# Will this change to a Trainium2 kernel pass its check?

The kernel runs 3 model parts in a row (llama1b, internvit, internlm) on the 8 cores of one Trainium2 chip. It is written with Tile and Bass and kept as a source tree under src/, which a build step joins into one file. The check builds it, runs it in the instruction-level simulator with the race detector on, and compares the outputs with a reference. The source before the change passes.

## The change

~~~diff
--- a/src/common/attention.py
+++ b/src/common/attention.py
@@ -1,19 +1,17 @@
-from src.common.arena import Banks
 from src.common.base import ACT, ALU, BF16, F32, P, X, blocks
 from src.common.flip import flip
 class Attention:
-    def __init__(self, k, prefix, heads, tiles, q, key, v, put, causal):
-        self.kit, self.prefix, self.heads, self.tiles, self.q, self.k, self.v, self.put, self.causal = k, prefix, heads, tiles, q, key, v, put, causal
-    def banks(self, s, wide, flips, av):
-        arena = self.kit.arena
-        self.s, self.flips, self.av = Banks(arena, "s", s[0], s[1], wide), Banks(arena, "pT", *flips), Banks(arena, "av", *av)
-        self.wide = wide * 512
+    def __init__(self, k, prefix, heads, tiles, q, key, v, put, causal, banks):
+        self.kit, self.prefix, self.heads, self.tiles, self.q, self.k, self.v, self.put, self.causal, self.banks = k, prefix, heads, tiles, q, key, v, put, causal, banks
+    def bank(self, item, which, shape, dtype=F32):
+        of = self.banks(item["i"])[which]
+        return self.kit.arena.bank(of[item["n"] % len(of)], shape, dtype, ("s", "pT", "av")[which])
     def keys(self, i):
         return (i + 1) * P if self.causal else self.tiles * P
     def score(self, item):
         kit, i, h = self.kit, item["i"], item["h"]
         nc, mm, c, q, keys = kit.nc, kit.nc.tensor.matmul, kit.consts, self.q(h, i), self.keys(i)
-        s, full = self.s.get([P, self.wide]), keys - P if self.causal else keys
+        s, full = self.bank(item, 0, [P, -(-keys // 512) * 512]), keys - P if self.causal else keys
         for a, n in blocks(full, 512):
             mm(s[:, a : a + n], lhsT=q, rhs=self.k(h, a, a + n), start=True, stop=True)
         if self.causal:
@@ -25,7 +23,7 @@
         nc.scalar.activation(out=item["p"][:], in_=s[:, :keys], func=ACT.Exp, bias=top, accum_out=total)
     def turn(self, item):
         kit, keys = self.kit, self.keys(item["i"])
-        ps = self.flips.get([P, keys], BF16)
+        ps = self.bank(item, 1, [P, keys], BF16)
         for a, _ in blocks(keys, P):
             flip(kit, ps[:, a : a + P], item["p"][:, a : a + P])
         item["pT"] = kit.arena.get(self.prefix + ".pT", [P, keys], BF16)
@@ -41,7 +39,7 @@
         av = item["av"][:].rearrange("p (h e) -> p h e", h=n)
         kit.nc.vector.tensor_tensor(out=item["mix"][:], in0=av, in1=stat[:, 1, :n].unsqueeze(2).to_broadcast([P, n, 64]), op=ALU.mult)
     def finish(self, item):
-        ps = self.flips.get([P, self.heads // 2, P], BF16)
+        ps = self.bank(item, 1, [P, self.heads // 2, P], BF16)
         for a in range(self.heads // 2):
             flip(self.kit, ps[:, a, :], item["mix"][:, 2 * a : 2 * a + 2, :].rearrange("p h e -> p (h e)"))
         self.put(item["i"], ps)
@@ -52,7 +50,7 @@
             if n < len(todo):
                 i, h = todo[n]
                 if h == 0:
-                    shared = dict(stat=self.kit.arena.get(self.prefix + ".stat", [P, 2, 4], F32), av=self.av.get([P, self.heads * 64]))
+                    shared = dict(stat=self.kit.arena.get(self.prefix + ".stat", [P, 2, 4], F32), av=self.bank(dict(i=i, n=i), 2, [P, self.heads * 64]))
                 items.append(dict(i=i, h=h, n=n, **shared))
                 self.score(items[n])
             if 1 <= n <= len(todo):
--- a/src/common/consts.py
+++ b/src/common/consts.py
@@ -10,7 +10,7 @@
 PLAN = [
     ("c.ident", 256, 1, "load", "end"), ("c.mask", 256, 1, "load", "l.attn1"), ("c.perm", 256, 1, "load", "l.attn0"), ("c.small", 64, 8, "load", "end"),
     ("c.bn", 48, 2, "load", "end"), ("c.rows", 256, 1, "load", "l.attn0"), ("c.vecs", 4 * N_ROWS, 1, "load", "end"), ("c.identf", 512, 1, "load", "l.attn0"),
-    ("c.onesf", 512, 1, "load", "l.attn0"), ("c.pair", 512, 1, "load", "l.up0"), ("c.pick", 2 * PICK, 1, "load", "end"), ("c.half", 32, 1, "load", "end"),
+    ("c.onesf", 512, 1, "load", "l.attn0"), ("c.pair", 512, 1, "load", "l.up0"), ("c.pick", 2 * PICK, 1, "load", "end"), ("c.half", 32, 1, "load", "end"), ("c.row", 256, 1, "load", "end"),
 ]
 class Consts:
     def __init__(self, k):
@@ -23,6 +23,9 @@
         make_identity(nc, self.identf[:])
         nc.vector.memset(self.onesf[:], 1.0)
         make_causal_mask(nc, self.mask[:], mask_val=-1e30)
+        self.first_row = arena.get("c.row", [P, P], BF16)
+        nc.vector.memset(self.first_row[:], 0.0)
+        nc.vector.memset(self.first_row[0:1, :], 1.0)
     def fetch_vectors(self, k):
         self.rows, self.at, r = k.arena.get("c.rows", [N_ROWS, P], BF16), {}, 0
         for name, n in ROWS:
--- a/src/common/stream.py
+++ b/src/common/stream.py
@@ -1,9 +1,17 @@
 from src.common.base import BF16, P
+RING = 24
+class Stream:
+    def __init__(self, tc):
+        self.tc, self.n = tc, 0
+        self.sems = [tc.alloc_semaphore(f"weights{i}") for i in range(RING)]
+    def start(self, tile, dst, src):
+        sem, self.n = self.sems[self.n % RING], self.n + 1
+        with self.tc.tile_critical(name=f"load{self.n}", done={(sem, 16): [tile]}):
+            self.tc.nc.sync.dma_start(out=dst, in_=src).then_inc(sem, 16)
 def load(k, s, loads):
     for name, buffer, source, tiles, cols, step in loads:
         w = k.arena.get(buffer, [P, tiles, cols], BF16)
         setattr(s, name, w)
         for f in range(0, tiles, step):
-            src = k.ins[source][f * P : (f + step) * P, :].rearrange("(k p) f -> p k f", p=P)
-            k.nc.sync.dma_start(out=w[:, f : f + step, :], in_=src)
+            k.stream.start(w, w[:, f : f + step, :], k.ins[source][f * P : (f + step) * P, :].rearrange("(k p) f -> p k f", p=P))
 
--- a/src/internvit/attend.py
+++ b/src/internvit/attend.py
@@ -12,19 +12,20 @@
         at += owners * w
     return out
 def start(k, s):
-    nc, arena, half = k.nc, k.arena, lambda h: slice(h * 64, h * 64 + 64)
+    nc, arena = k.nc, k.arena
     s.mixT = [arena.get("v.mixT", [P, CORES, 64], BF16) for _ in range(2)]
     s.mixA = [arena.get("v.mixA", [P, CORES, 64], BF16) for _ in range(2)]
     for mix in s.mixT:
         nc.gpsimd.memset(mix[:], 0.0)
+def run(k, s):
+    nc, half = k.nc, lambda h: slice(h * 64, h * 64 + 64)
     def put(i, ps):
         for at, width, owners, r, row in pieces(i):
             dst = s.mixT[0 if i < 2 else 1][:, r : r + owners, row : row + width]
             nc.scalar.copy(dst, ps[:, 0, at : at + owners * width].rearrange("p (r m) -> p r m", r=owners))
-    s.attention = Attention(k, "v", HEADS, TILES, lambda h, i: s.q[half(h), i * P : (i + 1) * P], lambda h, a, b: s.k[half(h), a:b], lambda h, j: s.v[:, j, half(h)], put, False)
-    s.attention.banks((0, 4), 2, (4, 1), (5, 1))
-def run(s, group):
-    return s.attention.run(range(2) if group == 0 else range(2, TILES))
+    banks = lambda i: ((0, 2), (4,), (5,))
+    q = lambda h, i: s.q[:, i * P : (i + 1) * P]
+    return Attention(k, "v", HEADS, TILES, q, lambda h, a, b: s.k[:, h, a:b], lambda h, j: s.v[:, j, half(h)], put, False, banks).run(range(TILES))
 def send(x, s, group):
     x.scatter((s.mixA[group][:], s.mixT[group][:], "R p S m -> S p R m"))
 
--- a/src/internvit/down.py
+++ b/src/internvit/down.py
@@ -1,4 +1,4 @@
-from src.common.base import ALU, BF16, P
+from src.common.base import ALU, BF16, F32, P
 from src.common.matmul import chain, links
 from src.internvit.config import D, KH, TILES
 ROWS = {1: (0, 0, 32), 2: (0, 32, 64), 3: (1, 64, 128)}
@@ -16,13 +16,15 @@
     return slice(tiles[0] - 1, tiles[-1])
 def send(x, s, tiles):
     x.scatter((s.recv[:, part(tiles), :], s.send[:, part(tiles), :], "R (S i) j f -> S (R i) j f"))
-def total(k, s, base, tiles, banks):
+def total(k, s, tiles, banks):
     nc = k.nc
     half, a, b = ROWS[tiles[0]]
     rows, at = slice(a, b), 64 * half
     for n in range(2):
         ps, cols = banks.get([P, 512]), slice(n * 512, (n + 1) * 512)
-        chain(k, ps[at : at + 64, :], ((k.consts.picker(j % 3), s.recv[:, j - 1, cols]) for j in tiles), at=at)
-        nc.vector.tensor_tensor(out=s.x1[rows, cols], in0=ps[rows, :], in1=s.ls_m[rows, cols], op=ALU.mult)
-        nc.vector.tensor_tensor(out=s.y[rows, cols], in0=s.x1[rows, cols], in1=base[rows, cols], op=ALU.add)
+        pairs = [(k.consts.picker(j % 3), s.recv[:, j - 1, cols]) for j in tiles] + [(k.consts.first_row[:, :64], s.b_down[:, cols])]
+        chain(k, ps[at : at + 64, :], pairs, at=at)
+        t = k.arena.get("v.t", [P, 512], F32)
+        nc.vector.tensor_tensor(out=t[rows, :], in0=ps[rows, :], in1=s.ls_m[rows, cols], op=ALU.mult)
+        nc.vector.tensor_tensor(out=s.y[rows, cols], in0=t[rows, :], in1=s.x1[rows, cols], op=ALU.add)
 
--- a/src/internvit/norm.py
+++ b/src/internvit/norm.py
@@ -1,5 +1,5 @@
 from src.common import norms
-from src.common.base import ALU, BF16, F32, P
+from src.common.base import BF16, P
 from src.common.flip import flip_row, put
 from src.internvit.config import COUNT, D, EPS, KD, OWN, ROW
 def half(group):
@@ -18,11 +18,4 @@
         put(k, hT[:, f, :], ps[:, f, own], vec(gain, f), vec(bias, f), "scalar" if f % 3 == 2 else "vector")
     x.gather((s.hA[group][:], hT[:], "R p k m -> S p k (R m)"))
     yield
-def base(k, buffer, src, bias, scale):
-    out = k.arena.get(buffer, [P, D], F32)
-    for group in range(2):
-        rows = half(group)
-        k.nc.gpsimd.tensor_tensor(out=out[rows, :], in0=bias[rows, :], in1=scale[rows, :], op=ALU.mult)
-        k.nc.gpsimd.tensor_tensor(out=out[rows, :], in0=out[rows, :], in1=src[rows, :], op=ALU.add)
-    return out
 
--- a/src/internvit/oproj.py
+++ b/src/internvit/oproj.py
@@ -4,12 +4,13 @@
 from src.internvit.norm import half
 def start(k, s):
     s.x1 = k.arena.get("v.x1", [P, D], F32)
-def run(k, s, group, base, bank):
+def run(k, s, group, x, bank):
     nc, rows = k.nc, half(group)
     for n in range(2):
         ps, cols = k.arena.bank(bank + n, [P, 512], name="o"), slice(n * 512, (n + 1) * 512)
-        yield from links(k, ps[rows, :], ((s.mixA[group][:, f, :], s.w_o[:, f, cols]) for f in range(KD)), at=64 * group)
+        pairs = [(s.mixA[group][:, f, :], s.w_o[:, f, cols]) for f in range(KD)] + [(k.consts.first_row[:, :64], s.b_o[:, cols])]
+        yield from links(k, ps[rows, :], pairs, at=64 * group)
         nc.vector.tensor_tensor(out=s.x1[rows, cols], in0=ps[rows, :], in1=s.ls_a[rows, cols], op=ALU.mult)
-        nc.vector.tensor_tensor(out=s.x1[rows, cols], in0=s.x1[rows, cols], in1=base[rows, cols], op=ALU.add)
+        nc.vector.tensor_tensor(out=s.x1[rows, cols], in0=s.x1[rows, cols], in1=x[rows, cols], op=ALU.add)
     yield
 
--- a/src/internvit/plan.py
+++ b/src/internvit/plan.py
@@ -2,9 +2,9 @@
 PLAN = [
     ("v.w_q", KD * 256, 1, "l.up1", "v.qkv"), ("v.w_k", KD * 256, 1, "l.up1", "v.qkv"), ("v.w_v", KD * 256, 1, "l.up1", "v.qkv"),
     ("v.w_o", KD * D * 2, 1, "l.up1", "v.oproj"), ("v.w_up", KD * HID * 2, 1, "l.down1", "v.up"), ("v.w_down", KH * D * 2, 1, "l.down1", "v.down"),
-    ("v.rows_a", D * 2, 2, "v.qkv", "v.oproj"), ("v.rows_m", D * 2, 2, "v.attn", "v.down"), ("v.b_v", 256, 1, "l.up1", "v.qkv"), ("v.base_a", D * 4, 1, "v.attn", "v.oproj"), ("v.base_m", D * 4, 1, "v.up", "v.down"),
+    ("v.rows_a", D * 2, 2, "v.qkv", "v.oproj"), ("v.rows_m", D * 2, 2, "v.attn", "v.down"), ("v.b_v", 256, 1, "l.up1", "v.qkv"), ("v.t", 2048, 2, "v.up", "v.down"),
     ("v.h", D * 2, 2, "l.up1", "v.up"), ("v.hT", KD * 96, 2, "l.up1", "v.up"), ("v.hA0", KD * 512, 1, "l.up1", "v.up"), ("v.hA1", KD * 768, 1, "l.up1", "v.up"),
-    ("v.bq", 8, 1, "l.down1", "v.qkv"), ("v.q", N * 2, 1, "l.down1", "v.attn"), ("v.k", N * 2, 1, "l.down1", "v.attn"), ("v.v", TILES * 256, 1, "l.down1", "v.attn"),
+    ("v.bq", 8, 1, "l.down1", "v.qkv"), ("v.q", N * 2, 1, "l.down1", "v.attn"), ("v.k", N * 4, 1, "l.down1", "v.attn"), ("v.v", TILES * 256, 1, "l.down1", "v.attn"),
     ("v.p", N * 2, 3, "v.attn", "v.attn"), ("v.pT", N * 2, 3, "v.attn", "v.attn"), ("v.stat", 32, 4, "v.attn", "v.attn"), ("v.mix", 256, 2, "v.attn", "v.attn"),
     ("v.mixT", 8 * 128, 2, "v.attn", "v.oproj"), ("v.mixA", 8 * 128, 2, "v.attn", "v.oproj"),
     ("v.x1", D * 4, 1, "v.attn", "v.down"), ("v.hid", KH * N * 2, 1, "v.up", "v.down"),
--- a/src/internvit/qkv.py
+++ b/src/internvit/qkv.py
@@ -3,17 +3,24 @@
 from src.internvit.config import COUNT, FIRST, GROUP_TILES, KD, N, TILES
 def start(k, s):
     arena = k.arena
-    s.q, s.k, s.v = arena.get("v.q", [P, N], BF16), arena.get("v.k", [P, N], BF16), arena.get("v.v", [P, TILES, P], BF16)
+    s.q, s.k, s.v = arena.get("v.q", [P, N], BF16), arena.get("v.k", [P, 2, N], BF16), arena.get("v.v", [P, TILES, P], BF16)
+    for h in range(2):
+        k.nc.gpsimd.memset(s.k[64 - 64 * h : 128 - 64 * h, h, :], 0.0)
     s.b_q = arena.get("v.bq", [P, 1], F32)
     k.nc.vector.tensor_scalar(out=s.b_q[:], in0=k.consts.vec("internvit_b_q"), scalar1=0.125, scalar2=None, op0=ALU.mult)
 def run(k, s, group, banks):
     nc, h, first, count = k.nc, s.hA[group], FIRST[group], COUNT[group]
-    for dst, w, scale, bias in ((s.q, s.w_q, 0.125, s.b_q[:]), (s.k, s.w_k, 1.0, k.consts.vec("internvit_b_k"))):
+    cols, every = slice(first, first + count), slice(0, P)
+    for dsts, w, scale, bias in (
+        ([(every, s.q[:, cols])], s.w_q, 0.125, s.b_q),
+        ([(rows, s.k[rows, h, cols]) for h, rows in enumerate((slice(0, 64), slice(64, P)))], s.w_k, 1.0, k.consts.vec("internvit_b_k")),
+    ):
         ps = banks.get([P, count])
         yield from links(k, ps[:], ((w[:, f, :], h[:, f, :]) for f in range(KD)))
-        nc.scalar.activation(out=dst[:, first : first + count], in_=ps[:], func=ACT.Identity, scale=scale, bias=bias)
+        for rows, dst in dsts:
+            nc.scalar.activation(out=dst, in_=ps[rows, :], func=ACT.Identity, scale=scale, bias=bias[rows, :])
     for t in range(GROUP_TILES[group]):
         ps = banks.get([P, P])
-        yield from links(k, ps[:], ((h[:, f, t * P : (t + 1) * P], s.w_v[:, f, :]) for f in range(KD)))
-        nc.vector.tensor_tensor(out=s.v[:, first // P + t, :], in0=ps[:], in1=s.b_v[:], op=ALU.add)
+        yield from links(k, ps[:], [(h[:, f, t * P : (t + 1) * P], s.w_v[:, f, :]) for f in range(KD)] + [(k.consts.first_row[:], s.b_v[:])])
+        nc.vector.tensor_copy(s.v[:, first // P + t, :], ps[:])
 
--- a/src/llama1b/attend.py
+++ b/src/llama1b/attend.py
@@ -3,24 +3,20 @@
 from src.common.base import BF16, CORES, P
 from src.llama1b.config import HALF, HEADS, TILES
 def start(k, s):
-    nc, arena, half = k.nc, k.arena, lambda h: slice(h % 2 * 64, h % 2 * 64 + 64)
+    nc, arena = k.nc, k.arena
     s.mixT = [arena.get("l.mixT", [P, 2, HALF], BF16) for _ in range(2)]
     s.mixO = [arena.get("l.mixO", [P, 2, CORES, owners.FOLD], BF16) for _ in range(2)]
     for mix in s.mixO:
         nc.gpsimd.memset(mix[:, :, :, owners.OWN :], 0.0)
+def run(k, s):
+    nc = k.nc
     def put(i, ps):
         dst = owners.tile_view(s.mixT[i // 3][:], 3)
         for a in range(2):
             nc.scalar.copy(dst[:, a, i % 3], ps[:, a, :].rearrange("p (r i) -> p r i", i=owners.RUN))
-    s.attention = Attention(
-        k, "l", HEADS, TILES, lambda h, i: s.q[i // 3][half(h), h // 2, i % 3 * P : (i % 3 + 1) * P], lambda h, a, b: s.k[half(h), a:b], lambda h, j: s.v[:, j, :], put, True
-    )
-def run(s, half):
-    if half == 0:
-        s.attention.banks((0, 2), 1, (2, 2), (4, 1))
-    else:
-        s.attention.banks((0, 4), 2, (4, 1), (5, 1))
-    return s.attention.run(range(3 * half, 3 * half + 3))
+    banks = lambda i: ((0, 2), (1, 3), (4,)) if i < 4 else ((0, 2), (4,), (5,))
+    q = lambda h, i: s.q[i // 3][:, h // 2, i % 3 * P : (i % 3 + 1) * P]
+    return Attention(k, "l", HEADS, TILES, q, lambda h, a, b: s.k[:, h % 2, a:b], lambda h, j: s.v[:, j, :], put, True, banks).run(range(TILES))
 def dst(s, half):
     return s.mixO[half][:, :, :, : owners.OWN]
 def send(x, s, half):
--- a/src/llama1b/load.py
+++ b/src/llama1b/load.py
@@ -7,13 +7,15 @@
     nc, arena = k.nc, k.arena
     s.x = [arena.get("l.x", [P, D], BF16) for _ in range(TILES)]
     for t in range(3):
-        nc.sync.dma_start(out=s.x[t][:], in_=k.ins["llama1b_x"][t * P : (t + 1) * P, :])
+        fetch_tile(k, s, t)
     raw, s.g_a = arena.get("l.g_raw", [P, KD], BF16), arena.get("l.g_a", [P, KD], F32)
     nc.scalar.dma_start(out=raw[:], in_=k.ins["llama1b_g_a"].rearrange("(p k) -> p k", k=KD))
     nc.vector.tensor_copy(s.g_a[:], raw[:])
 def fetch_rest(k, s):
     for t in range(3, TILES):
-        k.nc.sync.dma_start(out=s.x[t][:], in_=k.ins["llama1b_x"][t * P : (t + 1) * P, :])
+        fetch_tile(k, s, t)
+def fetch_tile(k, s, t):
+    k.stream.start(s.x[t], s.x[t][:], k.ins["llama1b_x"][t * P : (t + 1) * P, :])
 def run(k, s):
     nc, arena = k.nc, k.arena
     banks, s.r = Banks(arena, "flip", 0, 5), arena.get("l.r", [P, 2, 8], F32)
--- a/src/llama1b/plan.py
+++ b/src/llama1b/plan.py
@@ -7,7 +7,7 @@
     ("l.xT0", KD * HALF * 2, 1, "load", "l.qkv"), ("l.xT1", KD * HALF * 2, 1, "load", "l.attn0"), ("l.diag", 512, 2, "load", "l.attn0"),
     ("l.trig", TILES * 64, 2, "load", "load"), ("l.trig4", TILES * 256, 2, "load", "load"), ("l.trigT", T * 2, 2, "load", "l.attn0"), ("l.trigR", HALF * 4, 2, "load", "l.attn0"),
     ("l.qb", HALF * 2, 2, "l.qkv", "l.attn0"), ("l.rot", HALF * 4, 4, "l.qkv", "l.attn0"),
-    ("l.q", 2 * HALF * 2, 2, "l.qkv", "l.attn1"), ("l.k", T * 2, 1, "l.qkv", "l.attn1"), ("l.v", TILES * 128, 1, "l.qkv", "l.attn1"),
+    ("l.q", 2 * HALF * 2, 2, "l.qkv", "l.attn1"), ("l.k", T * 4, 1, "l.qkv", "l.attn1"), ("l.v", TILES * 128, 1, "l.qkv", "l.attn1"),
     ("l.p", T * 2, 3, "l.attn0", "l.attn1"), ("l.pT", T * 2, 3, "l.attn0", "l.attn1"), ("l.stat", 32, 4, "l.attn0", "l.attn1"), ("l.mix", 512, 2, "l.attn0", "l.attn1"),
     ("l.mixT", 2 * HALF * 2, 2, "l.attn0", "l.attn1"), ("l.mixO", 2 * 8 * 64 * 2, 2, "l.attn0", "l.up0"), ("l.res", WIDE * 2, 2, "l.attn0", "l.up0"),
     ("l.x1", WIDE * 4, 2, "l.attn1", "v.oproj"), ("l.g_m", WIDE * 2, 2, "l.attn0", "l.up0"), ("l.h", WIDE * 2, 1, "l.attn1", "l.up0"), ("l.hT", KD * 48 * 2, 2, "l.attn1", "l.up0"),
--- a/src/llama1b/qkv.py
+++ b/src/llama1b/qkv.py
@@ -6,14 +6,17 @@
 def start(k, s):
     arena = k.arena
     s.q = [arena.get("l.q", [P, 2, HALF], BF16) for _ in range(2)]
-    s.k, s.v = arena.get("l.k", [P, T], BF16), arena.get("l.v", [P, TILES, 64], BF16)
+    s.k, s.v = arena.get("l.k", [P, 2, T], BF16), arena.get("l.v", [P, TILES, 64], BF16)
+    for h in range(2):
+        k.nc.gpsimd.memset(s.k[64 - 64 * h : 128 - 64 * h, h, :], 0.0)
     s.w_kk = arena.get("l.w_kk", [P, KD, 2, 64], BF16)
     k.nc.vector.tensor_copy(s.w_kk[:], s.w_k[:].unsqueeze(2).to_broadcast([P, KD, 2, 64]))
 def run(k, s, c, banks):
     nc, acc, swaps = k.nc, Banks(k.arena, "qkv", banks, 2), Banks(k.arena, "swap", banks + 2, 1)
     tables = rope.scaled(k, s, c)
-    parts = [(s.k[:, c * HALF : (c + 1) * HALF], lambda f: s.w_kk[:, f].rearrange("p a e -> p (a e)"), 1.0)]
-    parts += [(s.q[c][:, a, :], lambda f, a=a: s.w_q[:, f, a * P : (a + 1) * P], 0.125) for a in range(2)]
+    heads = [slice(0, 64), slice(64, P)]
+    parts = [([(rows, s.k[rows, h, c * HALF : (c + 1) * HALF]) for h, rows in enumerate(heads)], lambda f: s.w_kk[:, f].rearrange("p a e -> p (a e)"), 1.0)]
+    parts += [([(slice(0, P), s.q[c][:, a, :])], lambda f, a=a: s.w_q[:, f, a * P : (a + 1) * P], 0.125) for a in range(2)]
     open_turn = None
     for dst, w, scale in parts:
         ps = acc.get([P, HALF])
--- a/src/llama1b/rope.py
+++ b/src/llama1b/rope.py
@@ -5,7 +5,7 @@
     s.trig_raw = []
     for name in ("llama1b_cos", "llama1b_sin"):
         raw = k.arena.get("l.trig", [P, TILES, 32], BF16)
-        k.nc.scalar.dma_start(out=raw[:], in_=k.ins[name].rearrange("(t p) e -> p t e", p=P))
+        k.nc.scalar.dma_start(out=raw[:], in_=k.ins[name].rearrange("(p t) e -> p t e", t=TILES))
         s.trig_raw.append(raw)
 def tables(k, s):
     nc, arena, s.trig = k.nc, k.arena, []
@@ -15,7 +15,7 @@
         ps, flat = arena.bank(5 + n, [P, T], BF16, "trig"), arena.get("l.trigT", [P, T], BF16)
         for t in range(TILES):
             flip(k, ps[:, t * P : (t + 1) * P], four[:, t].rearrange("p a e -> p (a e)"))
-        nc.vector.tensor_copy(flat[:], ps[:])
+        nc.vector.tensor_copy(flat[:].rearrange("p (c t) -> p t c", t=TILES), ps[:].rearrange("p (t c) -> p t c", t=TILES))
         s.trig.append(flat)
     s.perm = arena.get("c.perm", [P, P], BF16)
     ident, view = (x[:].rearrange("p (h s e) -> p h s e", h=2, s=2) for x in (k.consts.ident, s.perm))
@@ -38,10 +38,11 @@
     k.nc.scalar.mul(flat[:], src, scale)
     k.nc.tensor.matmul(ps, lhsT=s.perm[:], rhs=flat[:], start=True, stop=True)
     return flat
-def turn(k, tables, dst, flat, ps):
+def turn(k, tables, dsts, flat, ps):
     (cos, sin), shape = tables, [P, HALF]
     a, b = k.arena.get("l.rot", shape, F32), k.arena.get("l.rot", shape, F32)
     k.nc.vector.tensor_tensor(out=a[:], in0=flat[:], in1=cos[:], op=ALU.mult)
     k.nc.vector.tensor_tensor(out=b[:], in0=ps, in1=sin[:], op=ALU.mult)
-    k.nc.vector.tensor_tensor(out=dst, in0=a[:], in1=b[:], op=ALU.add)
+    for rows, dst in dsts:
+        k.nc.vector.tensor_tensor(out=dst, in0=a[rows, :], in1=b[rows, :], op=ALU.add)
 
--- a/src/llama1b/weights.py
+++ b/src/llama1b/weights.py
@@ -4,7 +4,7 @@
 def qkv(k, s):
     for name, cols in (("w_k", 64), ("w_q", COLS), ("w_v", 64)):
         w = k.arena.get("l." + name, [P, KD, cols], BF16)
-        k.nc.sync.dma_start(out=w[:], in_=k.ins["llama1b_" + name].rearrange("(p k) f -> p k f", k=KD))
+        k.stream.start(w, w[:], k.ins["llama1b_" + name].rearrange("(p k) f -> p k f", k=KD))
         setattr(s, name, w)
 def o_and_up(k, s):
     stream.load(k, s, [("w_o", "l.w_o", "llama1b_w_o", KD, D, 2), ("w_gate", "l.w_gate", "llama1b_w_gate", KD, HID, 4), ("w_up", "l.w_up", "llama1b_w_up", KD, HID, 4)])
--- a/src/schedule.py
+++ b/src/schedule.py
@@ -5,6 +5,7 @@
 from src.common.arena import Arena, Banks
 from src.common.base import BF16, P
 from src.common.exchange import opened
+from src.common.stream import Stream
 from src.common.order import advance, drain, weave
 from src.internlm import down as m_down
 from src.internlm import norm as m_norm
@@ -23,7 +24,7 @@
 from src.llama1b import attend, down, load, oproj, plan, qkv, rope, up, weights
 from src.llama1b.config import WIDE, place
 ORDER = "load l.qkv l.attn0 l.attn1 l.up0 l.down0 l.up1 l.down1 v.qkv v.attn v.oproj v.up v.down m.up m.down end".split()
-IN_ORDER = {mybir.EngineType.PE, mybir.EngineType.Activation, mybir.EngineType.DVE, mybir.EngineType.Pool}
+IN_ORDER = {mybir.EngineType.PE, mybir.EngineType.Activation, mybir.EngineType.DVE, mybir.EngineType.Pool, mybir.EngineType.SP}
 def llama_attention(k, s):
     enter, s.hA, s.hid, s.x1, s.recv, s.send = k.arena.enter, [], [], [], {}, {}
     load.fetch(k, s)
@@ -40,15 +41,16 @@
     enter("l.attn0")
     weights.o_and_up(k, s)
     oproj.residual(k, s)
+    k.consts.vectors(k, 3)
     attend.start(k, s)
-    k.consts.vectors(k, 3)
+    attention = attend.run(k, s)
     with opened(k, [attend.dst(s, 0)]) as x:
-        weave(attend.run(s, 0), qkv.run(k, s, 1, 5), 6)
+        weave(attention, qkv.run(k, s, 1, 5), 8, 0, 12)
+        enter("l.attn1")
+        advance(attention, 3)
         attend.send(x, s, 0)
-    enter("l.attn1")
-    attention = attend.run(s, 1)
     with opened(k, oproj.landing(k, s, 0), 4) as x:
-        weave(attention, oproj.run(k, s, 0, x, 6), 4, 2, 11)
+        weave(attention, oproj.run(k, s, 0, x, 6), 5, 3, 11)
     with opened(k, [attend.dst(s, 1)]) as x:
         drain(attention)
         attend.send(x, s, 1)
@@ -101,13 +103,12 @@
     v_weights.rows(k, v, "v.rows_m", ("b_down", "ls_m"))
     v_attend.start(k, v)
     v_oproj.start(k, v)
-    base = v_norm.base(k, "v.base_a", x0, v.b_o, v.ls_a)
+    attention = v_attend.run(k, v)
     with opened(k, [v.mixA[0][:]]) as x:
-        drain(v_attend.run(v, 0))
+        advance(attention, 7)
         v_attend.send(x, v, 0)
-    attention = v_attend.run(v, 1)
     with opened(k, v_norm.landing(k, v, 0)) as x:
-        weave(attention, v_oproj.run(k, v, 0, base, 6), 3, 3, 9)
+        weave(attention, v_oproj.run(k, v, 0, x0, 6), 6, 3, 6)
         drain(v_norm.run(k, v, 0, v.x1, "internvit_g_m", "internvit_b_m", 6, x))
     with opened(k, [v.mixA[1][:]]) as x:
         drain(attention)
@@ -116,13 +117,12 @@
     m_weights.down(k, m)
     for half in range(2):
         down.total(k, s, half, 1, Banks(k.arena, "total", 0, 2))
-    drain(v_oproj.run(k, v, 1, base, 6))
+    drain(v_oproj.run(k, v, 1, x0, 6))
 def internvit_mlp(k, s, v, m):
     enter = k.arena.enter
     enter("v.up")
     v.hid = k.arena.get("v.hid", [P, KH, N], BF16)
     v_down.start(k, v)
-    base = v_norm.base(k, "v.base_m", v.x1, v.b_down, v.ls_m)
     banks, sums = Banks(k.arena, "up", 0, 4), Banks(k.arena, "sum", 4, 2)
     with opened(k, v_norm.landing(k, v, 1)) as x:
         weave(v_up.run(k, v, 0, banks), v_norm.run(k, v, 1, v.x1, "internvit_g_m", "internvit_b_m", 6, x), 0.15)
@@ -131,34 +131,34 @@
         v_down.send(x, v, [1])
     drain(v_up.run(k, v, 1, banks))
     with opened(k, m_norm.landing(k, m)) as x:
-        v_down.total(k, v, base, [1], sums)
+        v_down.total(k, v, [1], sums)
         weave(v_down.share(k, v, [2, 3, 4, 5], banks), m_norm.rows(k, m, v.y[:32, :], 6, x), 0.2)
     enter("v.down")
     m_norm.gain(k, m)
     with opened(k, [v.recv[:, 1:5, :]]) as x:
         v_down.send(x, v, [2, 3, 4, 5])
-    return base, sums
-def finish(k, s, v, m, base, sums):
+    return sums
+def finish(k, s, v, m, sums):
     y0, y1 = collect.Collector(k, "y0_whole", k.outs[0]), collect.Collector(k, "y1_whole", k.outs[1])
     y0.send([(s.y[b], place(h, b) * 64, 3 * h, 3, slice(b * WIDE, (b + 1) * WIDE)) for b in range(2) for h in range(2)])
-    y0.store()
-    v_down.total(k, v, base, [2], sums)
-    v_down.total(k, v, base, [3, 4, 5], sums)
+    v_down.total(k, v, [2], sums)
+    v_down.total(k, v, [3, 4, 5], sums)
     y1.send([(v.y, 16, 0, 2, slice(0, 1024)), (v.y, 64, 2, 3, slice(0, 1024))])
-    y1.store()
     k.arena.enter("m.up")
     drain(m_up.run(k, m))
+    y0.store()
+    y1.store()
     m_down.residual(k, m, y1.whole)
     k.arena.enter("m.down")
     m_down.run(k, m)
 def run(tc, ins, outs):
     with ExitStack() as stack:
-        k = SimpleNamespace(tc=tc, nc=tc.nc, ins=ins, outs=outs, exchanges=0)
+        k = SimpleNamespace(tc=tc, nc=tc.nc, ins=ins, outs=outs, exchanges=0, stream=Stream(tc))
         k.arena = Arena(tc, stack, consts.PLAN + plan.PLAN + v_plan.PLAN + m_plan.PLAN, ORDER)
         stack.enter_context(tc.manual_schedule(engines=IN_ORDER))
         s, v, m = SimpleNamespace(), SimpleNamespace(hA={}), SimpleNamespace()
         llama_attention(k, s)
         llama_mlp(k, s, v, m)
         internvit_attention(k, s, v, m)
-        finish(k, s, v, m, *internvit_mlp(k, s, v, m))
+        finish(k, s, v, m, internvit_mlp(k, s, v, m))
 
~~~

## Review

The change touches the weight stream, attention banks, padded key tiles and the collector order. How does the arena place SBUF buffers and PSUM banks?

~~~text
$ cat -n src/common/arena.py | sed -n '1,59p'
1	from random import Random
2	from src.common.base import F32, size_of
3	LIMIT = 207 * 1024
4	ALIGN = 64
5	BANK = 2048
6	def up(n):
7	    return -(-n // ALIGN) * ALIGN
8	def fit(rows, at):
9	    placed, where, top = [], {}, 0
10	    for name, size, copies, first, last in rows:
11	        total, a, b = up(size) * copies, at[first], at[last]
12	        offset = 0
13	        for lo, hi in sorted((o, o + n) for o, n, c, d in placed if not (d < a or b < c)):
14	            if offset + total <= lo:
15	                break
16	            offset = max(offset, hi)
17	        placed.append((offset, total, a, b))
18	        where[name] = (offset, up(size), copies)
19	        top = max(top, offset + total)
20	    return where, top
21	def pack(rows, order):
22	    at = {stage: i for i, stage in enumerate(order)}
23	    dice = Random(1)
24	    for n in range(2000):
25	        key = lambda r: -up(r[1]) * r[2] * (1 if n == 0 else dice.uniform(0.4, 1) * (1 + n % 3 * (at[r[4]] - at[r[3]])))
26	        where, top = fit(sorted(rows, key=key), at)
27	        if top <= LIMIT:
28	            return where
29	    live = {s: sum(up(r[1]) * r[2] for r in rows if at[r[3]] <= at[s] <= at[r[4]]) for s in order}
30	    raise AssertionError(f"the buffers do not fit; bytes live in each stage: {live}")
31	class Arena:
32	    def __init__(self, tc, stack, rows, order):
33	        self.where, self.order, self.now = pack(rows, order), order, 0
34	        self.life = {name: (order.index(first), order.index(last)) for name, _, _, first, last in rows}
35	        self.sbuf = stack.enter_context(tc.sbuf_pool(name="arena", bufs=1))
36	        self.psum = stack.enter_context(tc.psum_pool(name="banks", bufs=1))
37	        self.turn = {}
38	    def enter(self, stage):
39	        self.now = self.order.index(stage)
40	    def get(self, name, shape, dtype):
41	        first, last = self.life[name]
42	        assert first <= self.now <= last, f"{name} in stage {self.order[self.now]}"
43	        offset, size, copies = self.where[name]
44	        n = self.turn[name] = self.turn.get(name, -1) + 1
45	        free = size_of(dtype)
46	        for d in shape[1:]:
47	            free *= d
48	        assert free <= size, f"{name}: {free} > {size} bytes"
49	        return self.sbuf.tile(list(shape), dtype, offset=offset + n % copies * size, name=name.replace(".", "_"))
50	    def bank(self, first, shape, dtype=F32, name="bank"):
51	        return self.psum.tile(list(shape), dtype, offset=first * BANK, name=name)
52	class Banks:
53	    def __init__(self, arena, name, first, count, width=1):
54	        self.arena, self.name, self.width = arena, name, width
55	        self.starts, self.n = list(range(first, first + count, width)), 0
56	    def get(self, shape, dtype=F32):
57	        start = self.starts[self.n % len(self.starts)]
58	        self.n += 1
59	        return self.arena.bank(start, shape, dtype, self.name)
~~~

In which order does the old program issue loads, exchanges and attention, and which phases does it enter where?

~~~text
$ cat -n src/schedule.py | sed -n '1,80p'
1	from contextlib import ExitStack
2	from types import SimpleNamespace
3	from concourse import mybir
4	from src.common import collect, consts
5	from src.common.arena import Arena, Banks
6	from src.common.base import BF16, P
7	from src.common.exchange import opened
8	from src.common.order import advance, drain, weave
9	from src.internlm import down as m_down
10	from src.internlm import norm as m_norm
11	from src.internlm import plan as m_plan
12	from src.internlm import up as m_up
13	from src.internlm import weights as m_weights
14	from src.internvit import attend as v_attend
15	from src.internvit import down as v_down
16	from src.internvit import norm as v_norm
17	from src.internvit import oproj as v_oproj
18	from src.internvit import plan as v_plan
19	from src.internvit import qkv as v_qkv
20	from src.internvit import up as v_up
21	from src.internvit import weights as v_weights
22	from src.internvit.config import KH, N
23	from src.llama1b import attend, down, load, oproj, plan, qkv, rope, up, weights
24	from src.llama1b.config import WIDE, place
25	ORDER = "load l.qkv l.attn0 l.attn1 l.up0 l.down0 l.up1 l.down1 v.qkv v.attn v.oproj v.up v.down m.up m.down end".split()
26	IN_ORDER = {mybir.EngineType.PE, mybir.EngineType.Activation, mybir.EngineType.DVE, mybir.EngineType.Pool}
27	def llama_attention(k, s):
28	    enter, s.hA, s.hid, s.x1, s.recv, s.send = k.arena.enter, [], [], [], {}, {}
29	    load.fetch(k, s)
30	    weights.qkv(k, s)
31	    load.fetch_rest(k, s)
32	    rope.fetch(k, s)
33	    k.consts = consts.Consts(k)
34	    k.consts.fetch_vectors(k)
35	    drain(load.run(k, s))
36	    rope.tables(k, s)
37	    enter("l.qkv")
38	    qkv.start(k, s)
39	    drain(qkv.run(k, s, 0, 0))
40	    enter("l.attn0")
41	    weights.o_and_up(k, s)
42	    oproj.residual(k, s)
43	    attend.start(k, s)
44	    k.consts.vectors(k, 3)
45	    with opened(k, [attend.dst(s, 0)]) as x:
46	        weave(attend.run(s, 0), qkv.run(k, s, 1, 5), 6)
47	        attend.send(x, s, 0)
48	    enter("l.attn1")
49	    attention = attend.run(s, 1)
50	    with opened(k, oproj.landing(k, s, 0), 4) as x:
51	        weave(attention, oproj.run(k, s, 0, x, 6), 4, 2, 11)
52	    with opened(k, [attend.dst(s, 1)]) as x:
53	        drain(attention)
54	        attend.send(x, s, 1)
55	def llama_mlp(k, s, v, m):
56	    enter = k.arena.enter
57	    enter("l.up0")
58	    ups = up.run(k, s, 0)
59	    with opened(k, oproj.landing(k, s, 1), 4) as x:
60	        o = oproj.run(k, s, 1, x, 6)
61	        advance(o, 32)
62	        weave(ups, o, 0.1, 0, 60)
63	    enter("l.down0")
64	    weights.down(k, s)
65	    with opened(k, down.landing(k, s, 0, 0)) as x:
66	        drain(ups, down.share(k, s, 0, 0, Banks(k.arena, "y", 0, 4)))
67	        down.send(x, s, 0, 0)
68	    enter("l.up1")
69	    v_weights.attention(k, v)
70	    v_weights.b_v(k, v)
71	    s.y = [k.arena.get("l.y", [P, WIDE], BF16) for _ in range(2)]
72	    ups = up.run(k, s, 1)
73	    advance(ups, 80)
74	    with opened(k, v_norm.landing(k, v, 0)) as x:
75	        down.total(k, s, 0, 0, Banks(k.arena, "total", 6, 2))
76	        weave(ups, v_norm.run(k, v, 0, s.y[0], "internvit_g_a", "internvit_b_a", 6, x), 0.1, 0, 60)
77	    drain(ups)
78	    enter("l.down1")
79	    v_weights.mlp(k, v)
80	    m_weights.up(k, m)
~~~

The change fixes the banks of src/common/attention.py per tile. In which pipeline order do score, turn and finish ask for PSUM banks in the old loop?

~~~text
$ cat -n src/common/attention.py | sed -n '1,66p'
1	from src.common.arena import Banks
2	from src.common.base import ACT, ALU, BF16, F32, P, X, blocks
3	from src.common.flip import flip
4	class Attention:
5	    def __init__(self, k, prefix, heads, tiles, q, key, v, put, causal):
6	        self.kit, self.prefix, self.heads, self.tiles, self.q, self.k, self.v, self.put, self.causal = k, prefix, heads, tiles, q, key, v, put, causal
7	    def banks(self, s, wide, flips, av):
8	        arena = self.kit.arena
9	        self.s, self.flips, self.av = Banks(arena, "s", s[0], s[1], wide), Banks(arena, "pT", *flips), Banks(arena, "av", *av)
10	        self.wide = wide * 512
11	    def keys(self, i):
12	        return (i + 1) * P if self.causal else self.tiles * P
13	    def score(self, item):
14	        kit, i, h = self.kit, item["i"], item["h"]
15	        nc, mm, c, q, keys = kit.nc, kit.nc.tensor.matmul, kit.consts, self.q(h, i), self.keys(i)
16	        s, full = self.s.get([P, self.wide]), keys - P if self.causal else keys
17	        for a, n in blocks(full, 512):
18	            mm(s[:, a : a + n], lhsT=q, rhs=self.k(h, a, a + n), start=True, stop=True)
19	        if self.causal:
20	            mm(s[:, full:keys], lhsT=q, rhs=self.k(h, full, keys), start=True, stop=False)
21	            mm(s[:, full:keys], lhsT=c.ident[:], rhs=c.mask[:], start=False, stop=True)
22	        top, total = item["stat"][:, 0, h : h + 1], item["stat"][:, 1, h : h + 1]
23	        nc.vector.tensor_reduce(out=top, in_=s[:, :keys], op=ALU.max, axis=X, negate=True)
24	        item["p"] = kit.arena.get(self.prefix + ".p", [P, keys], BF16)
25	        nc.scalar.activation(out=item["p"][:], in_=s[:, :keys], func=ACT.Exp, bias=top, accum_out=total)
26	    def turn(self, item):
27	        kit, keys = self.kit, self.keys(item["i"])
28	        ps = self.flips.get([P, keys], BF16)
29	        for a, _ in blocks(keys, P):
30	            flip(kit, ps[:, a : a + P], item["p"][:, a : a + P])
31	        item["pT"] = kit.arena.get(self.prefix + ".pT", [P, keys], BF16)
32	        (kit.nc.scalar.copy if item["n"] % 5 == 4 else kit.nc.vector.tensor_copy)(item["pT"][:], ps[:])
33	    def product(self, item):
34	        h, n = item["h"], self.keys(item["i"]) // P
35	        for j in range(n):
36	            self.kit.nc.tensor.matmul(item["av"][:, h * 64 : h * 64 + 64], lhsT=item["pT"][:, j * P : (j + 1) * P], rhs=self.v(h, j), start=j == 0, stop=j == n - 1)
37	    def divide(self, item):
38	        kit, n, stat = self.kit, self.heads, item["stat"]
39	        kit.nc.vector.reciprocal(stat[:, 1, :n], stat[:, 1, :n])
40	        item["mix"] = kit.arena.get(self.prefix + ".mix", [P, n, 64], BF16)
41	        av = item["av"][:].rearrange("p (h e) -> p h e", h=n)
42	        kit.nc.vector.tensor_tensor(out=item["mix"][:], in0=av, in1=stat[:, 1, :n].unsqueeze(2).to_broadcast([P, n, 64]), op=ALU.mult)
43	    def finish(self, item):
44	        ps = self.flips.get([P, self.heads // 2, P], BF16)
45	        for a in range(self.heads // 2):
46	            flip(self.kit, ps[:, a, :], item["mix"][:, 2 * a : 2 * a + 2, :].rearrange("p h e -> p (h e)"))
47	        self.put(item["i"], ps)
48	    def run(self, tiles):
49	        todo, items = [(i, h) for i in tiles for h in range(self.heads)], []
50	        last = lambda n: 0 <= n < len(todo) and todo[n][1] == self.heads - 1
51	        for n in range(len(todo) + 4):
52	            if n < len(todo):
53	                i, h = todo[n]
54	                if h == 0:
55	                    shared = dict(stat=self.kit.arena.get(self.prefix + ".stat", [P, 2, 4], F32), av=self.av.get([P, self.heads * 64]))
56	                items.append(dict(i=i, h=h, n=n, **shared))
57	                self.score(items[n])
58	            if 1 <= n <= len(todo):
59	                self.turn(items[n - 1])
60	            if 2 <= n < len(todo) + 2:
61	                self.product(items[n - 2])
62	            if last(n - 2):
63	                self.divide(items[n - 2])
64	            if last(n - 3):
65	                self.finish(items[n - 3])
66	            yield
~~~

The reads showed that new tiles from i=4 on take pT in bank 4 while tile i=3 has its av in bank 4, and that run() turns item n - 1 before it multiplies item n - 2. That is hazard one. Another hazard may lie in the ring semaphores of the stream. What do the docs state on overlap, release and waits of tiles placed at an explicit offset?

~~~text
$ grep -rnE 'offset=|overlap|releas|deadlock|tile_critical|manual_schedule' docs
(library or docs, not printed)
~~~

The grep over docs pointed to programming-models/02-tile.md line 29, which names a section on tile offsets. On which lines of that page do tile offsets, critical sections and semaphores stand?

~~~text
$ grep -rnE '^#|offset|tile_critical|deadlock|cycle' docs/trainium-docs/programming-models/02-tile.md
(library or docs, not printed)
~~~

The docs grep pointed to 02-tile.md lines 46 to 64, where an offset tile's first write is said to wait for the last use of every tile written earlier on its bytes. Lines 116 to 180 hold the critical sections. What limits a tile that is used again after an overlapping one is written?

~~~text
$ cat -n docs/trainium-docs/programming-models/02-tile.md | sed -n '46,122p'
(library or docs, not printed)
~~~

Lines 116 to 208 of 02-tile.md hold the rules on done= and manual order. What do they demand of a semaphore used by many sections?

~~~text
$ cat -n docs/trainium-docs/programming-models/02-tile.md | sed -n '123,202p'
(library or docs, not printed)
~~~

src/schedule.py weaves with arguments such as 6 and 4, 2, 11. How does src/common/order.py step the two generators?

~~~text
$ cat -n src/common/order.py | sed -n '1,17p'
1	def drain(*stages):
2	    for stage in stages:
3	        for _ in stage:
4	            pass
5	def advance(stage, steps):
6	    for _ in range(steps):
7	        next(stage, None)
8	def weave(main, side, rate, skip=0, steps=10**6):
9	    due = 0.0
10	    for n in range(steps):
11	        if next(main, main) is main:
12	            break
13	        due += rate if n >= skip else 0
14	        while due >= 1:
15	            due -= 1
16	            next(side, None)
17	    drain(side)
~~~

Line 48 of 02-tile.md showed that an offset tile's first write waits for the last use of tiles written earlier on its bytes, and order.py that weave only steps generators. Hazard one now needs the values. How many heads, tiles and columns has the Llama part?

~~~text
$ cat -n src/llama1b/config.py | sed -n '1,19p'
1	from src.common.base import EIGHT
2	NAME = "llama1b"
3	T, D = 768, 2048
4	TILES = T // 128
5	KD = D // 128
6	HEADS = 4
7	COLS = 256
8	HID = 1024
9	KH = HID // 128
10	HALF = 384
11	WIDE = 1024
12	PARTS = [slice(f, f + 4) for f in range(0, KD, 4)]
13	EPS = 1e-6
14	SHARDS = {
15	    "llama1b_w_q": (None, EIGHT), "llama1b_w_k": (None, EIGHT), "llama1b_w_v": (None, EIGHT),
16	    "llama1b_w_gate": (None, EIGHT), "llama1b_w_up": (None, EIGHT), "llama1b_w_down": (EIGHT, None),
17	}
18	def place(half, block):
19	    return half if block == 0 else 1 - half
~~~

Llama has HEADS = 4 and TILES = 6, so items 12 to 15 belong to i=3 and item 16 opens i=4. The change also adds matmuls of first_row with s.b_o, s.b_down and s.b_v, so each row of those tiles has to be finite. How does InternViT load them, and on how many partitions?

~~~text
$ cat -n src/internvit/weights.py | sed -n '1,15p'
1	from src.common import stream
2	from src.common.base import BF16, P
3	from src.internvit.config import D, HID, KD, KH
4	def attention(k, s):
5	    stream.load(k, s, [(n, "v." + n, "internvit_" + n, KD, P, KD) for n in ("w_q", "w_k", "w_v")] + [("w_o", "v.w_o", "internvit_w_o", KD, D, 4)])
6	def mlp(k, s):
7	    stream.load(k, s, [("w_up", "v.w_up", "internvit_w_up", KD, HID, KD), ("w_down", "v.w_down", "internvit_w_down", KH, D, KH)])
8	def rows(k, s, buffer, names):
9	    for name in names:
10	        row = k.arena.get(buffer, [P, D], BF16)
11	        k.nc.scalar.dma_start(out=row[:], in_=k.ins["internvit_" + name][:].partition_broadcast(P))
12	        setattr(s, name, row)
13	def b_v(k, s):
14	    s.b_v = k.arena.get("v.b_v", [P, P], BF16)
15	    k.nc.scalar.dma_start(out=s.b_v[:], in_=k.ins["internvit_b_v"][:].partition_broadcast(P))
~~~

The manual schedule lines of 02-tile.md go on from 202. What do lines 202 to 216 say when the written order conflicts with a wait?

~~~text
$ cat -n docs/trainium-docs/programming-models/02-tile.md | sed -n '202,232p'
(library or docs, not printed)
~~~

The flips write pT in bank 4 at step 17, if flip() is a PE transpose. Which engine does src/common/flip.py use?

~~~text
$ cat -n src/common/flip.py | sed -n '1,17p'
1	from src.common.base import ACT, ALU, P
2	def flip(k, out_psum, src, row=0):
3	    block = slice(row, row + src.shape[0])
4	    k.nc.tensor.transpose(out_psum, src, k.consts.ident[block, block])
5	def flip_row(k, ps, src, row=0):
6	    for f in range(src.shape[1] // P):
7	        flip(k, ps[:, f, : src.shape[0]], src[:, f * P : (f + 1) * P], row)
8	def put(k, dst, src, gain=None, bias=None, engine="vector"):
9	    nc = k.nc
10	    if engine == "scalar":
11	        nc.scalar.activation(out=dst, in_=src, func=ACT.Identity, scale=1.0 if gain is None else gain, bias=0.0 if bias is None else bias)
12	    elif gain is None:
13	        nc.vector.tensor_copy(dst, src)
14	    elif bias is None:
15	        nc.vector.tensor_scalar(out=dst, in0=src, scalar1=gain, scalar2=None, op0=ALU.mult)
16	    else:
17	        nc.vector.tensor_scalar(out=dst, in0=src, scalar1=gain, scalar2=bias, op0=ALU.mult, op1=ALU.add)
~~~

The last reads answered that flip() is a PE transpose, and that by 02-tile.md line 206 the compile stops where a pool slot is needed that nothing frees but an instruction written later on the same engine. Does the build stop on the bank 4 cycle at item 16?

## Verdict

1. The change fixes PSUM banks per tile. In src/llama1b/attend.py, i < 4 has pT in 1 and 3 and av in 4; later tiles have pT in 4 and av in 5.
2. Before, half 0 (av in 4) was drained before half 1 (pT in 4) began. Now one run covers six tiles.
3. HEADS = 4: items 12 to 15 are i=3, item 16 opens i=4. By src/common/attention.py, steps 14 to 16 multiply items 12 to 14 into av in bank 4. Step 17 turns item 16, a PE transpose (flip.py line 4) into bank 4, before it multiplies item 15 into the old av and then divides it.
4. The transpose waits for the last use of the old av (02-tile.md line 48), the divide, which needs item 15's matmuls. Those stand behind it on PE, which IN_ORDER keeps in written order. Line 206 gives a deadlock at compile.
5. The ring semaphores gave no second forecast. Bias rows are broadcast to P partitions (weights.py lines 10 to 15), so finite. InternViT banks stay fixed, pT 4 and av 5.
6. Open: pack() might miss a placement; the stores moved behind m_up and the rope reordering were not worked through. Step 4 weighs most.

Forecast: deadlock.

## The check

~~~text
tile_stack_llama1b_internvit_internlm.py: 39 modules, 1106 lines
E   concourse.bass_interp.DeadlockException: Deadlock detected!
E   Tile l_w_down_1558 (needed by I-4367, InstRemoteWaitInc from src/common/stream.py:9) is waiting for a slot of tag 'offset=65536 bytes=32768 bufs=1 align_bytes=32' of pool 'arena' (bufs=1); live tiles on the bytes of that tag's free slots: l_w_o_545.
E   Tile pT_1085 (needed by I-1086, InstMatmult from src/common/flip.py:4) is waiting for a slot of tag 'offset=8192 bytes=2048 bufs=1 align_bytes=32' of pool 'banks' (bufs=1); all of that tag's slots are held by av_971.
E   If the tiles on a line above must be live at the same time, raise bufs= for their tag or give some of them another tag.
E   If tiles on the same bytes must be live at the same time, give one of them other bytes, for example with offset= or a larger ring window.
Core 0 deadlocked waiting for tile slot l_w_down_1558 (space=SB, bytes=4194304, tag=Some("offset=65536 bytes=32768 bufs=1 align_bytes=32_arena_95")) in I-4367
Core 0 deadlocked waiting for tile slot pT_1085 (space=PSUM, bytes=262144, tag=Some("offset=8192 bytes=2048 bufs=1 align_bytes=32_banks_98")) in I-1086
(cores stuck: [0]; every core's waits and its program are in check.log)
1 failed
~~~

## Finding the cause

The check answered yes: pT_1085 waits for bank 4 (offset 8192), held by av_971. The name l_w_down_1558 waits for l_w_o_545 too, likely because the matmuls that end l_w_o stand behind the same block. Does exchanging banks 4 and 5 for tiles 4 and 5 clear both lines?

The message names pT_1085, first written by the transpose of src/common/flip.py line 4, waiting for offset 8192 (bank 4), held by av_971. The banks lambda that the change put into src/llama1b/attend.py gives av bank 4 for i < 4, but pT bank 4 for i >= 4. In run() of src/common/attention.py, step 17 turns item 16 (i=4) before it multiplies item 15 (i=3) into that av and divides it. PE keeps the written order, and the transpose waits for the divide, which needs matmuls written behind it. The line on l_w_down_1558 and l_w_o_545 likely follows, since the output projection stands behind the same block. With av in bank 4 for each tile and pT in bank 5 from tile 4 on, the new av is first written at step 18, after the divide of step 17. Bank 5 is then free, since weave() has drained qkv.

~~~diff
--- a/src/llama1b/attend.py
+++ b/src/llama1b/attend.py
@@ -14,7 +14,7 @@
         dst = owners.tile_view(s.mixT[i // 3][:], 3)
         for a in range(2):
             nc.scalar.copy(dst[:, a, i % 3], ps[:, a, :].rearrange("p (r i) -> p r i", i=owners.RUN))
-    banks = lambda i: ((0, 2), (1, 3), (4,)) if i < 4 else ((0, 2), (4,), (5,))
+    banks = lambda i: ((0, 2), (1, 3), (4,)) if i < 4 else ((0, 2), (5,), (4,))
     q = lambda h, i: s.q[i // 3][:, h // 2, i % 3 * P : (i % 3 + 1) * P]
     return Attention(k, "l", HEADS, TILES, q, lambda h, a, b: s.k[:, h % 2, a:b], lambda h, j: s.v[:, j, :], put, True, banks).run(range(TILES))
 def dst(s, half):
~~~

The scheduler should no longer report pT_1085 or l_w_down_1558 and the build should complete. The run then likely passes.

~~~text
tile_stack_llama1b_internvit_internlm.py: 39 modules, 1106 lines
Relative error of output 0 in the simulator: 4.107e-03
Relative error of output 1 in the simulator: 5.169e-03
Relative error of output 2 in the simulator: 6.528e-03
1 passed
~~~

## Why

The banks lambda in src/llama1b/attend.py gave av bank 4 for i < 4 and pT bank 4 from i = 4 on. In src/common/attention.py, step 17 turns item 16 before it multiplies and divides item 15. The transpose waited for a bank whose old av still needed matmuls written behind it on PE, and the build stopped, naming pT_1085 and av_971. Exchanging banks 4 and 5 for the later tiles was the sole edit, and that version passed. The line on l_w_down_1558 and l_w_o_545 went too; no run isolates how it arose. In these runs, a new tile on the previous tile's av bank failed where its first write was written before that av's last product and divide, and held where that write came after them.

Read before the verdict: src/common/arena.py:1-59, src/schedule.py:1-80, src/common/attention.py:1-66, docs/trainium-docs/programming-models/02-tile.md:46-122, docs/trainium-docs/programming-models/02-tile.md:123-202, src/common/order.py:1-17, src/llama1b/config.py:1-19, src/internvit/weights.py:1-15, docs/trainium-docs/programming-models/02-tile.md:202-232, src/common/flip.py:1-17.
